# Will this change to a Trainium2 kernel pass its check?

The kernel runs 3 model parts in a row (tinystar, lstm, stablelm) on the 8 cores of one Trainium2 chip. It is written with Tile and Bass and kept as a source tree under src/, which a build step joins into one file. The check builds it, runs it in the instruction-level simulator with the race detector on, and compares the outputs with a reference. The source before the change passes.

## The change

~~~diff
--- a/src/duet.py
+++ b/src/duet.py
@@ -40,21 +40,21 @@
     def pieces(self):
         low, high = (0, 1), (2, 3)
         return (
-            (self.pump(2), self.second_drive, self.own_inputs(0), self.by_step(2), self.by_step(3), self.drive(1, low)),
-            (self.pump(2), self.own_inputs(1), self.drive(1, high), self.turn(5)),
-            (self.pump(2), self.project(0), self.first_rows, self.by_step(4), self.by_step(5), self.drive(2, low)),
-            (self.pump(2), self.own_inputs(2), self.drive(2, high), self.statistics, self.turn(5)),
-            (self.pump(2), self.by_step(6), self.by_step(7), self.drive(3, low), self.turned),
-            (self.pump(2), self.own_inputs(3), self.drive(3, high), self.qkv(0), self.turn(3)),
-            (self.pump(2), self.project(1), self.qkv(1)),
-            (self.pump(2), self.project(2), self.qkv(2), self.rotate),
+            (self.pump(2), self.second_drive, self.own_inputs(0), self.turn(3)),
+            (self.pump(2), self.by_step(2), self.by_step(3), self.own_inputs(1), self.drive(1, low), self.drive(1, high), self.turn(1)),
+            (self.pump(2), self.by_step(4), self.project(0), self.first_rows, self.turn(4)),
+            (self.pump(2), self.by_step(5), self.own_inputs(2), self.drive(2, low), self.drive(2, high), self.statistics, self.turn(1)),
+            (self.pump(2), self.turned, self.by_step(6), self.qkv(0), self.turn(1)),
+            (self.pump(2), self.by_step(7), self.own_inputs(3), self.drive(3, low), self.drive(3, high), self.turn(1)),
+            (self.pump(2), self.project(1), self.qkv(1), self.turn(1)),
+            (self.pump(2), self.project(2), self.qkv(2), self.rotate, self.turn(1)),
         )
     def sends(self):
         ls, sl, gather = self.ls, self.sl, self.exchange.gather
         inputs = lambda n: lambda: start.send_inputs(ls, self.exchange, n)
         rows = lambda i: lambda: self.outputs.rows(self.exchange, ls, i)
         tokens = lambda: self.outputs.tokens(self.exchange, ls)
-        return ((inputs(4),), (inputs(5),), (lambda: gather(sl.x[:], ls.first[:]), inputs(6)), (inputs(7),), (rows(0),), (), (rows(1),),
+        return ((inputs(2), inputs(3)), (inputs(4),), (lambda: gather(sl.x[:], ls.first[:]), inputs(5)), (inputs(6),), (inputs(7), rows(0)), (), (rows(1),),
                 (rows(2), tokens))
     def run(self, x, outputs):
         self.outputs = outputs
--- a/src/lstm/config.py
+++ b/src/lstm/config.py
@@ -5,5 +5,5 @@
 GATES = (0, 1, 3, 2)
 IN, FORGET, OUT, CELL = range(4)
 PITCH = 256
-EARLY = 4
+EARLY = 2
 
--- a/src/lstm/start.py
+++ b/src/lstm/start.py
@@ -21,9 +21,9 @@
         s.done(s.dve, p.y0, arena.pairs[3])
         s.done(s.pe, p.y0, c.ident, arena.pairs[3])
     for n in range(EARLY):
-        send_inputs(p, exchange, n, hold=n == 1)
-def send_inputs(p, exchange, n, hold=False):
-    exchange.gather(p.xt[n][:], p.xsend[:, n].rearrange("p f b -> p (f b)"), hold=hold)
+        send_inputs(p, exchange, n)
+def send_inputs(p, exchange, n):
+    exchange.gather(p.xt[n][:], p.xsend[:, n].rearrange("p f b -> p (f b)"))
 def start_state(lanes, arena, c, p):
     nc = lanes.nc
     with Section(lanes, "start_state") as s:
--- a/src/stablelm/heads.py
+++ b/src/stablelm/heads.py
@@ -18,12 +18,13 @@
             i = k % 4
             norm.scale(s, lane, p.ht[:, k, :], ps[:, i * P:(i + 1) * P], p.vec[:, k:k + 1], p.vec[:, KT + k:KT + k + 1])
         s.give(6 + h, lane)
+        s.give(p.ht.name, lane)
         s.done(lane, p.ht, p.vec, arena.pairs[3])
     s.done(s.pe, p.xn, c.ident, arena.pairs[3])
 def project(s, arena, c, p, n):
     nc = s.lanes.nc
     bank, cols = 6 + n % 2, slice(n * OWN, (n + 1) * OWN)
-    s.claim(s.pe, bank)
+    s.claim(s.pe, bank, p.ht.name)
     ps = arena.bank(bank)[:, 0:OWN]
     for k in range(KT):
         nc.tensor.matmul(ps, lhsT=p.ht[:, k, :], rhs=p.w[n][:, k, :], start=k == 0, stop=False)
~~~

## Review

No result has been printed yet. The change reorders the pieces in src/duet.py, drops EARLY from 4 to 2, removes a hold and adds a give and claim on p.ht.name. Which files make up src/?

~~~text
$ wc -l src/*
    1 src/NAME
  206 src/build.py
   38 src/common/arena.py
   33 src/common/consts.py
   17 src/common/exchange.py
   15 src/common/moves.py
   29 src/common/norm.py
   67 src/common/order.py
   42 src/common/stream.py
    6 src/common/types.py
    7 src/common/warm.py
  111 src/duet.py
   60 src/lstm/cell.py
    8 src/lstm/config.py
   18 src/lstm/load.py
   31 src/lstm/plan.py
   32 src/lstm/project.py
   41 src/lstm/start.py
   25 src/lstm/steps.py
    9 src/main.py
   25 src/outputs.py
   53 src/schedule.py
  123 src/stablelm/attend.py
   10 src/stablelm/config.py
   87 src/stablelm/heads.py
   28 src/stablelm/keys.py
   41 src/stablelm/load.py
   15 src/stablelm/output.py
   50 src/stablelm/plan.py
  161 src/tinystar/attend.py
   14 src/tinystar/config.py
   72 src/tinystar/ffn.py
   17 src/tinystar/layers.py
   45 src/tinystar/load.py
   41 src/tinystar/plan.py
   66 src/tinystar/project.py
   57 src/tinystar/start.py
 1701 total
~~~

The listing shows 37 entries under src/, with src/duet.py at 111 lines and src/common/order.py at 67. How do pieces, sends, pump, turn and run in src/duet.py fit together, and in which order are they executed?

~~~text
$ cat -n src/duet.py | sed -n '1,80p'
1	from src.common import norm
2	from src.common.order import Section
3	from src.common.types import Act
4	from src.lstm import cell, project, start, steps
5	from src.stablelm import attend, heads, load, output
6	class Duet:
7	    def __init__(self, lanes, arena, c, ls, sl, keys, stream, exchange):
8	        self.lanes, self.arena, self.c, self.ls, self.sl, self.stream, self.exchange = lanes, arena, c, ls, sl, stream, exchange
9	        self.keys = keys
10	        self.own = [lanes.dma(f"own{i}") for i in range(5)]
11	    def turn(self, n):
12	        return lambda s: self.keys.turn(s, n)
13	    def pump(self, n):
14	        return lambda s: self.stream.pump(s, n)
15	    def drive(self, i, quarters, step=(0, 1)):
16	        return lambda s: cell.drive(s, self.arena, self.c, self.ls, i, quarters, step)
17	    def second_drive(self, s):
18	        s.pe.wait(s.dve, s.dve.n)
19	        self.drive(0, range(4), (1,))(s)
20	    def by_step(self, n):
21	        return lambda s: s.give(("inputs", n // 2), s.dve, cell.by_step(s, s.dve, self.ls, n // 2, n % 2))
22	    def own_inputs(self, i):
23	        def piece(s):
24	            s.sp.wait(s.dve, s.dve.n)
25	            project.own_columns(s, self.c, self.ls, i, self.own[i])
26	        return piece
27	    def project(self, i):
28	        return lambda s: project.pair(s, self.arena, self.c, self.ls, i, 7)
29	    def first_rows(self, s):
30	        project.first_rows(s, self.arena, self.c, self.ls, 6)
31	    def statistics(self, s):
32	        heads.statistics(s, self.sl)
33	        load.own_input(s, self.c, self.sl, self.own[4])
34	    def turned(self, s):
35	        heads.turned(s, self.arena, self.c, self.sl)
36	    def qkv(self, part):
37	        return lambda s: heads.project(s, self.arena, self.c, self.sl, part)
38	    def rotate(self, s):
39	        heads.rotate(s, self.sl)
40	    def pieces(self):
41	        low, high = (0, 1), (2, 3)
42	        return (
43	            (self.pump(2), self.second_drive, self.own_inputs(0), self.by_step(2), self.by_step(3), self.drive(1, low)),
44	            (self.pump(2), self.own_inputs(1), self.drive(1, high), self.turn(5)),
45	            (self.pump(2), self.project(0), self.first_rows, self.by_step(4), self.by_step(5), self.drive(2, low)),
46	            (self.pump(2), self.own_inputs(2), self.drive(2, high), self.statistics, self.turn(5)),
47	            (self.pump(2), self.by_step(6), self.by_step(7), self.drive(3, low), self.turned),
48	            (self.pump(2), self.own_inputs(3), self.drive(3, high), self.qkv(0), self.turn(3)),
49	            (self.pump(2), self.project(1), self.qkv(1)),
50	            (self.pump(2), self.project(2), self.qkv(2), self.rotate),
51	        )
52	    def sends(self):
53	        ls, sl, gather = self.ls, self.sl, self.exchange.gather
54	        inputs = lambda n: lambda: start.send_inputs(ls, self.exchange, n)
55	        rows = lambda i: lambda: self.outputs.rows(self.exchange, ls, i)
56	        tokens = lambda: self.outputs.tokens(self.exchange, ls)
57	        return ((inputs(4),), (inputs(5),), (lambda: gather(sl.x[:], ls.first[:]), inputs(6)), (inputs(7),), (rows(0),), (), (rows(1),),
58	                (rows(2), tokens))
59	    def run(self, x, outputs):
60	        self.outputs = outputs
61	        lanes, arena, c, ls, sl = self.lanes, self.arena, self.c, self.ls, self.sl
62	        start.turned(lanes, arena, c, ls, x, self.exchange)
63	        with Section(lanes, "wait") as s:
64	            self.keys.turn(s, 4)
65	        start.start_state(lanes, arena, c, ls)
66	        for n, (pieces, sends) in enumerate(zip(self.pieces(), self.sends())):
67	            steps.run(lanes, arena, c, ls, n, self.exchange, self.turn(5), pieces, sends)
68	            if n == 3:
69	                norm.power(lanes, c, sl, self.exchange.cc.last_trigger)
70	        with Section(lanes, "queries") as s:
71	            s.act.mark(lanes.nc.scalar.activation(c.spark[:], c.minus_half[:], Act.Exp))
72	            s.done(s.act, c.spark, c.minus_half)
73	            self.stream.pump(s, len(self.stream.loads) - self.stream.sent)
74	            heads.spread(s, self.arena, self.c, self.sl)
75	        self.decode()
76	        outputs.rows(self.exchange, ls, 3)
77	        outputs.store_tokens()
78	        for i in range(4):
79	            outputs.store_rows(i)
80	        for half in range(2):
~~~

src/duet.py lines 40 to 69 show steps.run taking n, a turn(5), one piece tuple and one send tuple for each step, after start.turned and start.start_state. How does src/lstm/steps.py place the pieces and sends around the step's own exchange?

~~~text
$ cat -n src/lstm/steps.py | sed -n '1,25p'
1	from src.common.order import Section
2	from src.lstm import cell
3	def run(lanes, arena, c, p, n, exchange, wait, pieces, after):
4	    i, t = divmod(n, 2)
5	    with Section(lanes, f"step{n}") as s:
6	        if n == 0:
7	            state = p.h0t
8	            first, ready = cell.back(s, arena, p, 0, 0, state)
9	            wait(s)
10	            ready, _ = (cell.by_step(s, s.dve, p, 0, k) for k in range(2))
11	            s.pe.wait(s.dve, ready)
12	            cell.drive(s, arena, c, p, 0, range(4), (0,))
13	            first = ready = s.pe.n
14	            s.done(s.pe, state)
15	        else:
16	            state = p.state[(n - 1) // 2]
17	            first, ready = cell.back(s, arena, p, i, t, state[:, (n - 1) % 2])
18	            s.hand(s.pe, state)
19	        cell.advance(s, arena, p, i, t, ready)
20	        s.sp.wait(s.pe, first)
21	        for piece in pieces:
22	            piece(s)
23	    exchange.gather(p.state[i][:, t], p.send[t][:])
24	    for piece in after:
25	        piece()
~~~

How do claim, give, done, wait and mark in src/common/order.py turn into semaphore waits?

~~~text
$ cat -n src/common/order.py | sed -n '1,67p'
1	class Lane:
2	    def __init__(self, engine, sem):
3	        self.engine, self.sem, self.n, self.seen = engine, sem, 0, {}
4	    def mark(self, inst, by=1):
5	        inst.then_inc(self.sem, by)
6	        self.n += by
7	        return self.n
8	    def wait(self, other, n):
9	        if n > self.seen.get(other, 0):
10	            self.engine.wait_ge(other.sem, n)
11	            self.seen[other] = n
12	    def wait_self(self):
13	        self.wait(self, self.n)
14	class Lanes:
15	    def __init__(self, tc):
16	        nc = tc.nc
17	        self.tc, self.nc = tc, nc
18	        self.pe = Lane(nc.tensor, tc.alloc_semaphore("lane_pe"))
19	        self.act = Lane(nc.scalar, tc.alloc_semaphore("lane_act"))
20	        self.dve = Lane(nc.vector, tc.alloc_semaphore("lane_dve"))
21	        self.pool = Lane(nc.gpsimd, tc.alloc_semaphore("lane_pool"))
22	        self.sp = Lane(nc.sync, None)
23	        self.dmas = []
24	    def dma(self, name):
25	        lane = Lane(None, self.tc.alloc_semaphore(name))
26	        self.dmas.append(lane)
27	        return lane
28	class Section:
29	    def __init__(self, lanes, name):
30	        self.lanes, self.name, self.keys, self.credits, self.arrivals = lanes, name, {}, {}, {}
31	        self.ends, self.hands = {}, []
32	        self.pe, self.act, self.dve, self.pool, self.sp = lanes.pe, lanes.act, lanes.dve, lanes.pool, lanes.sp
33	    def _all(self):
34	        return [self.pe, self.act, self.dve, self.pool, self.sp, *self.lanes.dmas]
35	    def __enter__(self):
36	        for lane in self._all():
37	            lane.n, lane.seen = 0, {}
38	        self.guard = self.lanes.tc.tile_critical(name=self.name, done=self.keys)
39	        self.guard.__enter__()
40	        return self
41	    def done(self, lane, *tensors):
42	        self.ends.setdefault(lane, {}).update((t.name, t) for t in tensors)
43	    def hand(self, lane, *tensors, skip=0):
44	        self.hands.append((lane, lane.n + skip, tensors))
45	    def give(self, what, lane, n=None):
46	        self.credits.setdefault(what, []).append((lane, lane.n if n is None else n))
47	    def claim(self, lane, *what):
48	        for one in what:
49	            for other, n in self.credits.pop(one, ()):
50	                lane.wait(other, n)
51	    def arrived(self, lane, tensor):
52	        for dma, n in self.arrivals.get(tensor.name, ()):
53	            lane.wait(dma, n)
54	    def load(self, lane, out, in_, *tensors, engine=None, run=None):
55	        cap = {"max_dma_last_dim": run} if run else {}
56	        n = lane.mark((engine or self.lanes.nc.sync).dma_start(out=out, in_=in_, **cap), 16)
57	        if tensors:
58	            self.done(lane, *tensors)
59	        return n
60	    def __exit__(self, *args):
61	        if args[0] is None:
62	            for lane, n, tensors in self.hands:
63	                self.keys.setdefault((lane.sem, min(n, lane.n)), []).extend(t[:] for t in tensors)
64	            for lane in self._all():
65	                if lane.n:
66	                    self.keys.setdefault((lane.sem, lane.n), []).extend(t[:] for t in self.ends.get(lane, {}).values())
67	        return self.guard.__exit__(*args)
~~~

src/lstm/steps.py line 20 makes the sync engine wait for the pe count in first before the pieces (in step 0 the count after cell.drive, later the first one of cell.back), and line 23 sends the gather after the section; src/common/order.py clears counts per section at line 37 and keys done tensors by count. What do back, by_step, drive and advance in src/lstm/cell.py read, write, claim and give?

~~~text
$ cat -n src/lstm/cell.py | sed -n '1,60p'
1	from src.common import moves
2	from src.common.types import P, Act, Alu
3	from src.lstm.config import CELL, FORGET, FT, IN, KT, OUT, PITCH, SEQS
4	def gates_of(arena, i):
5	    return arena.bank(2 * (i % 2), 2)
6	def fold(s, p):
7	    both = p.w_in[:, 0:2, :]
8	    s.dve.mark(s.lanes.nc.vector.tensor_tensor(both, both, p.w_in[:, FT:KT, :], Alu.add))
9	    s.done(s.dve, p.w_in)
10	def by_step(s, lane, p, i, t):
11	    src = p.xt[2 * i + t]
12	    view = src[:].rearrange("p r (f b) -> p f b r", f=FT)
13	    n = moves.copy(s, lane, p.xs[i][:, t].rearrange("p f (b r) -> p f b r", r=8), view)
14	    s.done(lane, p.xs[i], src)
15	    return n
16	def drive(s, arena, c, p, i, quarters, steps=(0, 1)):
17	    nc, gates = s.lanes.nc, gates_of(arena, i)
18	    s.claim(s.pe, ("inputs", i), ("gates", i % 2))
19	    for q in quarters:
20	        out = gates[:, q * PITCH + steps[0] * SEQS:q * PITCH + (steps[-1] + 1) * SEQS]
21	        for k in range(FT):
22	            nc.tensor.matmul(out, lhsT=p.w_in[:, k, q * P:(q + 1) * P], rhs=p.xs[i][:, steps[0]:steps[-1] + 1, k, :], start=i > 0 and q % 2 == 0 and k == 0, stop=False,
23	                             skip_group_check=True)
24	        last = nc.tensor.matmul(out, lhsT=p.b_in[:, q * P:(q + 1) * P], rhs=c.ones[:, 0:len(steps) * SEQS], start=False, stop=False,
25	                                skip_group_check=True)
26	    s.pe.mark(last)
27	    s.done(s.pe, p.w_in, p.b_in, p.xs[i], c.ones, arena.pairs[i % 2])
28	def back(s, arena, p, i, t, state):
29	    nc, gates = s.lanes.nc, gates_of(arena, i)
30	    for q in (IN, FORGET, OUT, CELL):
31	        at = q * PITCH + t * SEQS
32	        for k in range(KT):
33	            last = nc.tensor.matmul(gates[:, at:at + SEQS], lhsT=p.w_back[:, k, q * P:(q + 1) * P], rhs=state[:, k, :], start=i + t == 0 and q % 2 == 0 and k == 0,
34	                                    stop=k == KT - 1, skip_group_check=True)
35	            if q == IN and k == 0:
36	                first = s.pe.mark(last)
37	    s.done(s.pe, p.w_back, arena.pairs[i % 2])
38	    return first, s.pe.mark(last)
39	def advance(s, arena, p, i, t, ready):
40	    nc, gates = s.lanes.nc, gates_of(arena, i)
41	    view = gates.rearrange("p (q n) -> p q n", n=PITCH)[:, :, t * SEQS:(t + 1) * SEQS]
42	    old, new = p.cell[t], p.cell[1 - t]
43	    s.act.wait(s.pe, ready)
44	    sig = s.act.mark(nc.scalar.activation(p.gate[:, 0:3, :], view[:, 0:3, :], Act.Sigmoid))
45	    tan = s.act.mark(nc.scalar.activation(p.gate[:, CELL, :], view[:, CELL, :], Act.Tanh))
46	    s.give(("gates", i % 2), s.act, tan)
47	    s.hand(s.act, arena.pairs[i % 2])
48	    s.dve.wait(s.act, sig)
49	    s.dve.mark(nc.vector.tensor_tensor(p.prod[:, 1, :], p.gate[:, FORGET, :], old[:], Alu.mult))
50	    s.dve.wait(s.act, tan)
51	    s.dve.mark(nc.vector.tensor_tensor(p.prod[:, 0, :], p.gate[:, IN, :], p.gate[:, CELL, :], Alu.mult))
52	    s.dve.wait_self()
53	    n = s.dve.mark(nc.vector.tensor_tensor(new[:], p.prod[:, 0, :], p.prod[:, 1, :], Alu.add))
54	    s.act.wait(s.dve, n)
55	    n = s.act.mark(nc.scalar.activation(p.prod[:, 0, :], new[:], Act.Tanh))
56	    s.dve.wait(s.act, n)
57	    s.hand(s.act, p.gate, p.prod, new)
58	    s.dve.mark(nc.vector.tensor_tensor(p.send[t][:], p.gate[:, OUT, :], p.prod[:, 0, :], Alu.mult))
59	    s.hand(s.dve, p.send[t])
60	    s.hand(s.dve, p.gate, p.prod, *p.cell, skip=1)
~~~

src/common/order.py lines 36 and 37 reset every lane count on entry to a section, and lines 45 to 50 pair a give with a later claim by key. The diff lets turned and project share a key, so what do the functions of src/stablelm/heads.py claim and give now?

~~~text
$ cat -n src/stablelm/heads.py | sed -n '1,80p'
1	from src.common import moves, norm
2	from src.common.types import P, Alu, Axis
3	from src.stablelm.config import BATCH, E, EPS, GROUPS, HEADS, KT, OWN, PER, ROT
4	def halves(p):
5	    x = p.x[:].rearrange("b r n -> b (r n)")
6	    return [x[:, h * 512:(h + 1) * 512] for h in range(2)]
7	def statistics(s, p):
8	    norm.stats(s, halves(p), p, EPS)
9	    s.done(s.dve, p.x)
10	def turned(s, arena, c, p):
11	    ready = [norm.centre(s, p.xn[:, h * 512:(h + 1) * 512], x, p) for h, x in enumerate(halves(p))]
12	    s.done(s.dve, p.mv, p.rstd, p.xn, p.x)
13	    for h, lane in enumerate((s.dve, s.act)):
14	        ps = arena.bank16(6 + h)
15	        n = norm.turn(s, c, 6 + h, ps, [p.xn[:, k * P:(k + 1) * P] for k in range(4 * h, 4 * h + 4)], ready[h])
16	        lane.wait(s.pe, n)
17	        for k in (*range(4 * h, 4 * h + 4), *range(8 + 4 * h, 12 + 4 * h)):
18	            i = k % 4
19	            norm.scale(s, lane, p.ht[:, k, :], ps[:, i * P:(i + 1) * P], p.vec[:, k:k + 1], p.vec[:, KT + k:KT + k + 1])
20	        s.give(6 + h, lane)
21	        s.done(lane, p.ht, p.vec, arena.pairs[3])
22	    s.done(s.pe, p.xn, c.ident, arena.pairs[3])
23	def project(s, arena, c, p, n):
24	    nc = s.lanes.nc
25	    bank, cols = 6 + n % 2, slice(n * OWN, (n + 1) * OWN)
26	    s.claim(s.pe, bank)
27	    ps = arena.bank(bank)[:, 0:OWN]
28	    for k in range(KT):
29	        nc.tensor.matmul(ps, lhsT=p.ht[:, k, :], rhs=p.w[n][:, k, :], start=k == 0, stop=False)
30	    k = s.pe.mark(nc.tensor.matmul(ps, lhsT=c.ones[:, 0:P], rhs=p.bias[:, cols], start=False, stop=True))
31	    s.give(p.w[n].name, s.pe, k)
32	    lane = s.dve if n % 2 else s.act
33	    s.give(bank, lane, moves.copy_after(s, lane, p.qkv[:, cols], ps, (s.pe, k)))
34	    s.done(s.pe, p.ht, p.w[n], p.bias, c.ones, arena.pairs[3])
35	    s.done(lane, p.qkv, arena.pairs[3])
36	def rotate(s, p):
37	    nc = s.lanes.nc
38	    x = p.qkv[:, 0:2 * OWN].rearrange("p (h t r) -> p h t r", h=2 * HEADS, r=ROT)[:, :, 0:2, :]
39	    a, b = (p.rot[:, i, :].rearrange("p (h t r) -> p h t r", t=2, r=ROT) for i in range(2))
40	    s.dve.mark(nc.vector.tensor_tensor(a, x, p.cs[:, 0:2, :].unsqueeze(1).to_broadcast([P, 2 * HEADS, 2, ROT]), Alu.mult))
41	    for t in range(2):
42	        one = p.cs[:, 2 + t:3 + t, :].to_broadcast([P, 2 * HEADS, ROT])
43	        s.dve.mark(nc.vector.tensor_tensor(b[:, :, t, :], x[:, :, 1 - t, :], one, Alu.mult))
44	    s.dve.wait_self()
45	    n = s.dve.mark(nc.vector.tensor_tensor(x, a, b, Alu.add))
46	    s.dve.wait_self()
47	    q, k = p.qkv[:, 0:OWN], p.qkv[:, OWN:2 * OWN]
48	    s.dve.mark(nc.vector.tensor_tensor(k, q, k, Alu.mult))
49	    s.dve.wait_self()
50	    s.dve.mark(nc.vector.tensor_reduce(p.stat[:, 7, :], k.rearrange("p (h e) -> p h e", e=E), axis=Axis.X, op=Alu.add))
51	    s.act.wait(s.dve, n)
52	    for t in range(2):
53	        moves.copy(s, s.act, p.qd[:, :, t * E:(t + 1) * E], q.rearrange("p (h e) -> p h e", e=E))
54	    s.done(s.dve, p.qkv, p.rot, p.cs, p.stat)
55	    s.done(s.act, p.qkv, p.qd)
56	def regroup(s, p, ps, values, out, picks, rows=slice(0, P)):
57	    nc, n = s.lanes.nc, rows.stop - rows.start
58	    spread = p.conv[:, picks, 0:n].rearrange("p (c j) -> p c j", j=PER)
59	    cols = n // PER
60	    first = rows.start // PER
61	    wide = values[:, first:first + cols].unsqueeze(2).to_broadcast([P, cols, PER])
62	    k = s.dve.mark(nc.vector.tensor_tensor(spread, wide, p.place[:].unsqueeze(1).to_broadcast([P, cols, PER]), Alu.mult))
63	    s.pe.wait(s.dve, k)
64	    k = s.pe.mark(nc.tensor.matmul(ps[rows, 0:GROUPS], lhsT=p.conv[:, picks, 0:n], rhs=p.quarter[:], start=True, stop=True))
65	    k = moves.copy_after(s, s.dve, out[rows], ps[rows, 0:GROUPS], (s.pe, k))
66	    s.done(s.pe, p.conv, p.quarter)
67	    s.done(s.dve, p.conv, p.place, p.stat)
68	    return k
69	def spread(s, arena, c, p):
70	    nc = s.lanes.nc
71	    n = s.dve.mark(nc.vector.memset(p.qx[:], 0.0))
72	    for u, lane in enumerate((s.dve, s.act)):
73	        ps = arena.bank16(6 + u)
74	        s.claim(s.pe, 6 + u)
75	        lane.wait(s.pe, moves.turn(s, c, ps, [p.qd[:, 2 * u + i, :] for i in range(2)]))
76	        lane.wait(s.dve, n)
77	        src = ps[:, 0:2 * P].rearrange("p (h b) -> p h b", b=BATCH)
78	        out = p.qx[:].rearrange("p (h s) b -> p s h b", s=2)
79	        for t in range(2):
80	            rows = slice(t * E, (t + 1) * E)
~~~

src/lstm/steps.py line 23 calls exchange.gather after each step section, and the diff drops the hold argument from the gather in src/lstm/start.py. What does src/common/exchange.py do with hold, and which order does it give to the gathers?

~~~text
$ cat -n src/common/exchange.py | sed -n '1,17p'
1	from src.common.types import GROUPS
2	class Exchange:
3	    def __init__(self, tc, sems, buffers):
4	        self.tc, self.used = tc, 0
5	        self.open = tc.collective(replica_groups=GROUPS, shared_outs=buffers, sems=sems)
6	    def __enter__(self):
7	        self.cc = self.open.__enter__()
8	        return self
9	    def __exit__(self, *args):
10	        if args[0] is None:
11	            assert self.used == len(self.cc.sems), f"{self.used} sends"
12	        return self.open.__exit__(*args)
13	    def gather(self, every, mine, pattern="R p f -> S p R f", hold=False):
14	        sem = self.cc.sems[self.used]
15	        self.used += 1
16	        inc = self.cc.remote_dma_broadcast_einops(every, mine, remote_sem=sem, repeat=pattern)
17	        self.cc.wait_inc(sem, inc, acquire=[every], block_collective=hold)
~~~

src/common/exchange.py line 14 takes a semaphore per gather and line 17 passes hold as block_collective; src/stablelm/heads.py line 29 reads p.w[n] without an arrived call, and the diff moves qkv(0) from step 5 to step 4. Which loads go into the stream, and in what order, in src/schedule.py?

~~~text
$ cat -n src/schedule.py | sed -n '1,53p'
1	from src.common.arena import Arena
2	from src.common.consts import Consts
3	from src.common.exchange import Exchange
4	from src.common.order import Lanes, Section
5	from src.common.stream import Stream
6	from src.duet import Duet
7	from src.outputs import Outputs
8	from src.lstm import load as lstm_load
9	from src.lstm.config import STEPS
10	from src.lstm.plan import Plan as LstmPlan
11	from src.stablelm import load as stablelm_load
12	from src.stablelm.keys import Keys
13	from src.stablelm.plan import Plan as StablelmPlan
14	from src.tinystar import layers as tinystar
15	from src.tinystar import load as tinystar_load
16	from src.tinystar.plan import Plan as TinystarPlan
17	SENDS = 2 + STEPS + STEPS + 1 + 1 + STEPS // 2 + 2 + 2
18	def all_loads(ins, c, ts, ls, sl):
19	    first, second = tinystar_load.loads(ins, ts, 0), tinystar_load.loads(ins, ts, 1)
20	    halves = stablelm_load.cache(sl.keys, ins["stablelm_k_past"], 2)
21	    keys = [halves[i:i + 2] for i in range(0, len(halves), 2)]
22	    values = stablelm_load.cache(sl.values, ins["stablelm_v_past"], 2)
23	    w_q, w_k, w_v, w_o = stablelm_load.weights(ins, sl)
24	    slots = ts.slots.tensors
25	    for load in values[12:14]:
26	        load.over(sl.w[2])
27	    w_back, w_in, h0a, h0b, c0, *rest = lstm_load.loads(ins, c, ls)
28	    start = [c0.over(slots[6]), *rest, w_v.over(slots[6]), h0a.over(slots[0]), w_q.over(slots[0]), h0b.over(slots[1]), w_k.over(slots[1])]
29	    wkv, w_q1, w_o1 = second[:3]
30	    return [*first, wkv, *keys[0], w_q1, w_o1, *keys[1], *second[3:9], w_back, w_in, *keys[2], *keys[3], *second[9:], *keys[4], *start,
31	            *(half for pair in keys[5:] for half in pair), *values, w_o]
32	def run(tc, ins, outs):
33	    nc = tc.nc
34	    arena, lanes = Arena(nc), Lanes(tc)
35	    ts, ls, sl = TinystarPlan(arena), LstmPlan(arena), StablelmPlan(arena)
36	    c = Consts(lanes, arena)
37	    outputs = Outputs(nc, outs, c.pid)
38	    stream = Stream(lanes)
39	    stream.add(all_loads(ins, c, ts, ls, sl))
40	    keys = Keys(arena, c, sl)
41	    buffers = [*(t[:] for t in (*ts.kvall, *ls.xt, *ls.state, sl.x, *sl.mixall, *sl.y2all)), *outputs.buffers()]
42	    vectors = lanes.dma("sl_vectors")
43	    with Exchange(tc, SENDS, buffers) as exchange:
44	        def between():
45	            with Section(lanes, "sl_small") as s:
46	                stablelm_load.small(s, ins, sl, vectors)
47	        def before_last():
48	            with Section(lanes, "sl_columns") as s:
49	                stablelm_load.columns(s, arena, c, sl, 4)
50	        tinystar.run(lanes, arena, c, ts, stream, exchange, ins, between, before_last, keys)
51	        Duet(lanes, arena, c, ls, sl, keys, stream, exchange).run(ts.x, outputs)
52	    for half in range(2):
53	        outputs.store_last(sl.y2all[half], half)
~~~

src/schedule.py lines 28 to 31 put lstm start loads, w_v, w_q and w_k ahead of the single halves of keys[5:]. src/stablelm/heads.py line 29 reads p.ht and p.w[n]. Where are these tiles placed, and which of them share memory, in src/stablelm/plan.py?

~~~text
$ cat -n src/stablelm/plan.py | sed -n '1,50p'
1	from src.common.types import BF16, F32, P
2	from src.stablelm.config import BATCH, CHUNK, GROUPS, HALF, HEADS, KT, OWN, PER, ROT, RUN
3	KB = 1024
4	VALUES = (("ring", 18 * KB), ("ring", 27 * KB), ("ring", 36 * KB), ("ring", 45 * KB), ("raw", 0), ("ring", 0), ("ring", 54 * KB), ("raw", 8 * KB))
5	class Plan:
6	    def __init__(self, arena):
7	        const = arena.region("const", skip=14 * KB + 512)
8	        self.rows = const.take("sl_rows", [2 * KT, P], BF16)
9	        self.vec = const.take("sl_vec", [P, 2 * KT], F32)
10	        self.bias = const.take("sl_bias", [1, 3 * OWN], BF16)
11	        self.cs16 = const.take("sl_cs16", [P, 4, ROT], BF16)
12	        self.cs = const.take("sl_cs", [P, 4, ROT], F32)
13	        self.stack = const.take("sl_stack", [P, OWN // HEADS], BF16)
14	        self.place = const.take("sl_place", [P, PER], F32)
15	        self.quarter = const.take("sl_quarter", [P, GROUPS], F32)
16	        self.w = [arena.region("ring", skip=skip * KB).take(f"sl_w{n}", [P, KT, OWN], BF16) for n, skip in (("q", 0), ("k", 9), ("v", 54))]
17	        self.w_o = arena.region("ring", skip=9 * KB).take("sl_w_o", [P, KT, OWN], BF16)
18	        keys = arena.region("keys")
19	        self.keys = [keys.take(f"sl_k{i}", [P, CHUNK, RUN], BF16) for i in range(BATCH // CHUNK)]
20	        self.values = [arena.region(name, skip=skip).take(f"sl_v{i}", [P, CHUNK, RUN], BF16) for i, (name, skip) in enumerate(VALUES)]
21	        early = arena.region("act")
22	        self.x = early.take("sl_x", [P, 8, P], BF16)
23	        self.xown = early.take("sl_xown", [P, OWN], BF16)
24	        self.st = early.take("sl_st", [P, 2, 6], F32)
25	        self.mv = early.take("sl_mv", [P, 2], F32)
26	        self.rstd = early.take("sl_rstd", [P, 1], F32)
27	        self.stat = early.take("sl_stat", [P, 8, GROUPS], F32)
28	        early = arena.region("act", skip=3 * KB)
29	        self.qkv = early.take("sl_qkv", [P, 3 * OWN], F32)
30	        self.rot = early.take("sl_rot", [P, 2, 8 * 2 * ROT], F32)
31	        self.qd = early.take("sl_qd", [P, HEADS, P], BF16)
32	        self.qx = early.take("sl_qx", [P, 8, BATCH], BF16)
33	        self.y2all = [arena.region("act", skip=8 * KB).take(f"sl_y2all{i}", [P, 8, OWN], BF16) for i in range(2)]
34	        self.xn = arena.region("act", skip=43904).take("sl_xn", [P, HALF], BF16)
35	        late = arena.region("act", skip=12 * KB)
36	        self.quarters = late.take("sl_quarters", [P, GROUPS, P], F32)
37	        self.turned = late.take("sl_turned", [P, GROUPS, P], F32)
38	        self.back = late.take("sl_back", [P, GROUPS, P], BF16)
39	        self.weights = late.take("sl_weights", [P, GROUPS, P], BF16)
40	        self.px = [late.take(f"sl_px{g}", [P, 2, 8, PER], BF16) for g in range(GROUPS - 1)]
41	        self.px.append(arena.region("act", skip=43904).take("sl_px3", [P, 2, 8, PER], BF16))
42	        self.ht = arena.region("act", skip=26112).take("sl_ht", [P, KT, P], BF16)
43	        late = arena.region("act", skip=26112)
44	        self.m1 = late.take("sl_m1", [P, HEADS, P], BF16)
45	        self.mix32 = late.take("sl_mix32", [P, OWN], F32)
46	        self.mixb = late.take("sl_mixb", [P, OWN], BF16)
47	        self.mixt = [late.take(f"sl_mixt{i}", [P, 2, P // 2], BF16) for i in range(2)]
48	        self.y2 = late.take("sl_y2", [P, OWN], BF16)
49	        self.conv = late.take("sl_conv", [P, 2, P], F32)
50	        self.mixall = [late.take(f"sl_mixall{i}", [P, 8, 2, P // 2], BF16) for i in range(2)]
~~~

src/lstm/start.py gathers p.xsend[:, n] into p.xt[n], now later for n of 2 and 3. Where are xt, xs, xsend, state and xown placed, and do they share memory, in src/lstm/plan.py?

~~~text
$ cat -n src/lstm/plan.py | sed -n '1,31p'
1	from src.common.types import BF16, F32, P
2	from src.lstm.config import FT, HID, KT, PER, SEQS, STEPS
3	class Plan:
4	    def __init__(self, arena):
5	        early = arena.region("act", skip=3072)
6	        self.xt = [early.take(f"ls_xt{n}", [P, 8, FT * PER], BF16) for n in range(STEPS)]
7	        act = arena.region("act", skip=12 * 1024)
8	        self.state = [act.take(f"ls_state{i}", [P, 2, KT, SEQS], BF16) for i in range(4)]
9	        self.h0t = act.take("ls_h0t", [P, KT, SEQS], BF16)
10	        self.xs = [act.take(f"ls_xs{i}", [P, 2, FT, SEQS], BF16) for i in range(4)]
11	        self.xown = act.take("ls_xown", [P, STEPS, SEQS], BF16)
12	        self.send = [act.take(f"ls_send{i}", [P, SEQS], BF16) for i in range(2)]
13	        self.cell = [act.take(f"ls_cell{i}", [P, SEQS], F32) for i in range(2)]
14	        self.gate = act.take("ls_gate", [P, 4, SEQS], F32)
15	        self.prod = act.take("ls_prod", [P, 2, SEQS], F32)
16	        self.xsend = act.take("ls_xsend", [P, STEPS, FT, PER], BF16)
17	        self.yt = act.take("ls_yt", [P, 2, SEQS], BF16)
18	        self.y1 = [act.take(f"ls_y1{i}", [SEQS, 2, P], BF16) for i in range(4)]
19	        self.y0 = arena.region("act", skip=46080).take("y0", [P, FT * P], BF16)
20	        const = arena.region("const", skip=11 * 1024)
21	        self.w_own = const.take("ls_w_own", [P, KT, P], BF16)
22	        self.b_in = const.take("ls_b_in", [1, 4 * P], BF16)
23	        self.b_own = const.take("ls_b_own", [P, 1], F32)
24	        raw = arena.region("raw")
25	        self.w_in = raw.take("ls_w_in", [P, KT, 4 * P], BF16)
26	        self.w_back = raw.take("ls_w_back", [P, KT, 4 * P], BF16)
27	        self.h0 = [arena.region("ring", skip=(8 + 9 * i) * 1024).take(f"ls_h0{i}", [SEQS, HID // 2], BF16) for i in range(2)]
28	        late = arena.region("ring", skip=62 * 1024)
29	        self.c0 = late.take("ls_c0", [SEQS, P], BF16)
30	        self.b_row = late.take("ls_b_row", [1, P], BF16)
31	        self.first = late.take("ls_first", [P, P], BF16)
~~~

src/stablelm/plan.py shows sl_qkv at act offset 3 KB, where src/lstm/plan.py puts ls_xt from 3072, and sl_ht at 26112 in the act region, like ls_xt and ls_state. Which values have FT, KT, SEQS and PER in the config files?

~~~text
$ grep -rnE '^[A-Z_, 0-9]+ = ' src
src/main.py:2:EIGHT = ("core_a", "core_b", "hbm")
src/tinystar/config.py:1:LAYERS = 2
src/tinystar/config.py:2:TOKENS, D, HEADS, E, FFN = 1024, 768, 12, 64, 3072
src/tinystar/config.py:3:KT = D // 128
src/tinystar/config.py:4:EPS = 1e-5
src/tinystar/config.py:5:SCALE = 0.125
src/tinystar/config.py:6:NEG = -1e30
src/tinystar/config.py:7:JT = 8
src/tinystar/config.py:8:HALF = D // 2
src/tinystar/config.py:9:GROUPS, PER = 3, 4
src/tinystar/config.py:10:ROWS = 32
src/tinystar/config.py:11:G_A, B_A, G_M, B_M, B_UP, B_Q, B_KV = 0, 6, 12, 18, 24, 48, 60
src/tinystar/config.py:12:VECTORS = 61
src/tinystar/ffn.py:7:UP_BANKS = (4, 5, 0, 1, 4, 5)
src/tinystar/attend.py:6:PASS = (3, 1, 2, 0)
src/schedule.py:17:SENDS = 2 + STEPS + STEPS + 1 + 1 + STEPS // 2 + 2 + 2
src/common/arena.py:2:KB = 1024
src/common/arena.py:3:SIZES = {F32: 4, BF16: 2, U8: 1}
src/common/arena.py:4:REGIONS = {
src/common/arena.py:11:END = 160 * KB + 47616
src/common/stream.py:1:RING = 10
src/common/types.py:2:F32, BF16, U8 = mybir.dt.float32, mybir.dt.bfloat16, mybir.dt.uint8
src/common/types.py:4:CORES = 8
src/common/types.py:5:P = 128
src/common/types.py:6:GROUPS = [list(range(CORES))]
src/lstm/config.py:1:STEPS, SEQS, HID = 8, 96, 1024
src/lstm/config.py:2:KT = HID // 128
src/lstm/config.py:3:FT = 6
src/lstm/config.py:4:FIRST_I, PER = 32, 12
src/lstm/config.py:5:GATES = (0, 1, 3, 2)
src/lstm/config.py:6:IN, FORGET, OUT, CELL = range(4)
src/lstm/config.py:7:PITCH = 256
src/lstm/config.py:8:EARLY = 4
src/build.py:13:SRC = Path(__file__).resolve().parent
src/build.py:14:NAME = (SRC / "NAME").read_text().strip()
src/build.py:15:FUNCS = (ast.FunctionDef, ast.AsyncFunctionDef, ast.Lambda)
src/build.py:16:COMPS = (ast.ListComp, ast.SetComp, ast.DictComp, ast.GeneratorExp)
src/build.py:155:LOADED = {}
src/stablelm/config.py:1:BATCH, D, HEADS, E, PAST = 128, 2048, 4, 64, 128
src/stablelm/config.py:2:HALF = D // 2
(51 lines in all)
~~~

FT is 6 and PER 12, so each ls_xt takes 8 * 6 * 12 * 2 = 1152 bytes per partition. Which tinystar tiles lie on the act bytes that xt[2], xt[3] and the states take later?

~~~text
$ cat -n src/tinystar/plan.py | sed -n '1,41p'
1	from src.common.stream import Slots
2	from src.common.types import BF16, F32, P
3	from src.tinystar.config import B_Q, D, E, FFN, GROUPS, JT, KT, LAYERS, VECTORS
4	class Plan:
5	    def __init__(self, arena):
6	        act = arena.region("act")
7	        self.x = [act.take(f"ts_x{h}", [P, D // 2], F32) for h in range(2)]
8	        self.kvall = [act.take("ts_kvall0", [P, 8, P], BF16)]
9	        self.wkv = [act.take("ts_wkv0", [P, KT, P], BF16)]
10	        act = arena.region("act", skip=12 * 1024)
11	        self.kvall.append(act.take("ts_kvall1", [P, 8, P], BF16))
12	        self.wkv.append(act.take("ts_wkv1", [P, KT, P], BF16))
13	        self.xn = act.take("ts_xn", [P, D], BF16)
14	        self.ht = act.take("ts_ht", [P, KT, P], BF16)
15	        self.qt = act.take("ts_qt", [P, GROUPS, 512], BF16)
16	        self.kt = act.take("ts_kt", [P, JT, P], BF16)
17	        self.kv = act.take("ts_kv", [P, P], BF16)
18	        self.vrow = act.take("ts_vrow", [P, JT, P], BF16)
19	        self.vt = act.take("ts_vt", [P, JT, E], BF16)
20	        self.st = act.take("ts_st", [P, 2, 6], F32)
21	        self.mv = act.take("ts_mv", [P, 2], F32)
22	        self.rstd = act.take("ts_rstd", [P, 1], F32)
23	        self.top = act.take("ts_top", [P, 12], BF16)
24	        self.pt = [act.take(f"ts_pt{i}", [P, 512], BF16) for i in range(4)]
25	        self.ones = act.take("ts_ones", [P, E], BF16)
26	        self.inv = act.take("ts_inv", [P, 4], F32)
27	        self.diag = act.take("ts_diag", [P, 4, P], BF16)
28	        self.wide = act.take("ts_wide", [E, 512], F32)
29	        self.mix = act.take("ts_mix", [P, KT, P], BF16)
30	        self.hid = act.take("ts_hid", [P, FFN // P, P], BF16)
31	        const = arena.region("const", skip=2048)
32	        self.mask = const.take("ts_mask", [P, 2 * P], BF16)
33	        late = arena.region("act", skip=43904)
34	        assert act.at <= late.at
35	        self.maskt = late.take("ts_maskt", [P, 2, P], BF16)
36	        self.rows = [const.take(f"ts_rows{l}", [1, 2 * D], BF16) for l in range(LAYERS)]
37	        self.vrows = [const.take(f"ts_vrows{l}", [VECTORS - B_Q, P], BF16) for l in range(LAYERS)]
38	        self.vec16 = [const.take(f"ts_vec16{l}", [P, B_Q], BF16) for l in range(LAYERS)]
39	        self.vec = [const.take(f"ts_vec{l}", [P, VECTORS], F32) for l in range(LAYERS)]
40	        ring = arena.region("ring")
41	        self.slots = Slots([ring.take(f"ts_w{i}", [P, 6, D], BF16) for i in range(7)])
~~~

src/tinystar/plan.py puts ts_x at act 0 to 3072, ts_kvall0 and ts_wkv0 from 3072, and ts_kvall1 at 12288 under ls_state0; the key rules of tile_critical remain unread. Does the changed kernel pass the check?

## Verdict

1. The change sends xt[2] and xt[3] after step 0, drops the hold on xt[1], moves drives, turns and qkv(0), and adds a claim on p.ht.name.
2. Hold: ls_state0 lies over ts_kvall1 at act 12288. cell.by_step(0) and by_step(1) run on dve before the multiply in advance that writes p.send[0], so the state gather follows those arrivals.
3. Inputs: xt[2] to xt[7] are each sent before the section that copies them. The input sends remain 8, now 2 + 6 instead of 4 + 4.
4. own_inputs(1), (2) and (3) follow their by_step copies and wait for s.dve.n. Drives 1, 2 and 3 use the gate pair that the current step does not use.
5. qkv(0): w_q precedes the halves of keys[5:] in the stream. The new claim waits for both ht writers; bank 6 is claimed. qkv(0) writes the first OWN columns of sl_qkv, from 3072 on, over bytes of xt[0], read in step 0. sl_ht at 26112 to 30208 lies over xs[0] and part of xs[1], read in steps 0 and 1.
6. Weighing most: the lost hold on xt[1], closed by data. Still open: tile_critical's key rules, likely harmless.

Forecast: passes.

## The check

~~~text
tile_stack_tinystar_lstm_stablelm.py: 35 modules, 1532 lines
Relative error of output 0 in the simulator: 4.693e-03
Relative error of output 1 in the simulator: 4.977e-03
Relative error of output 2 in the simulator: 6.113e-03
1 passed
~~~

## What the pass rests on

The changed kernel passed with output errors of 4.693e-03, 4.977e-03 and 6.113e-03, so the open question on tile_critical did not fire. Step 4 now holds both turned and qkv(0), so the claim on p.ht.name is the new wait for the act half of sl_ht. Does the check fail when that claim alone is taken away?

In step 4 heads.turned writes half of sl_ht on dve and half on act, and heads.project(0) reads all 16 slices on pe in the same section. The claim on bank 6 waits for dve, since turned gives bank 6 from dve at h = 0. The act half, slices 4 to 7 and 12 to 15, is covered by the claim on p.ht.name. Without it the matmuls should read those slices with no order against the act writes, over bytes that ls_xs0 and ls_xs1 held before.

~~~diff
--- a/src/stablelm/heads.py
+++ b/src/stablelm/heads.py
@@ -24,7 +24,7 @@
 def project(s, arena, c, p, n):
     nc = s.lanes.nc
     bank, cols = 6 + n % 2, slice(n * OWN, (n + 1) * OWN)
-    s.claim(s.pe, bank, p.ht.name)
+    s.claim(s.pe, bank)
     ps = arena.bank(bank)[:, 0:OWN]
     for k in range(KT):
         nc.tensor.matmul(ps, lhsT=p.ht[:, k, :], rhs=p.w[n][:, k, :], start=k == 0, stop=False)
~~~

The kernel should build and fail in the run: likely a data race on sl_ht between the act writes and the pe matmuls, or else a bad read of slices not yet written by act.

~~~text
tile_stack_tinystar_lstm_stablelm.py: 35 modules, 1532 lines
E   concourse.bass_interp.WorkerRaceCondition: Worker process crashed during simulation: 1 (exit code 1), 3 (exit code 1), 4 (exit code 1), 5 (exit code 1), 6 (exit code 1), 7 (exit code 1)
E   Worker 1 raised bass_rust.RaceCondition: Single-core race (core 0)
E   READ(timed_kernel/sl_ht_228) without proper synchronization with prior op WRITE(timed_kernel/sl_ht_228) which is Activation instruction #187, but this READ is only synchronized with Activation instructions through #186.
E   Prior Instruction I-2906 : ACT Activation wait:S[lane_pe]>=242 out=[dt.bfloat16@timed_kernel/sl_ht_228_set+512:[[2048, 128], [1, 128]]] in=[dt.bfloat16@banks67_set+1024:[[2048, 128], [1, 128]], dt.float32@timed_kernel/sl_vec_180_set+20:[[32, 128], [1, 1]], dt.float32@timed_kernel/sl_vec_180_set+4:[[32, 128], [1, 1]], 0] func=ActivationFunctionType.Identity  update:S[lane_act]++1 layer=timed_kernel
E   Current Instruction I-2920 :  PE Matmult out=[dt.float32@banks67_set:[[1024, 128], [1, 256]]] in=[dt.bfloat16@timed_kernel/sl_wq_187_set+1024:[[4096, 128], [1, 256]], dt.bfloat16@timed_kernel/sl_ht_228_set+512:[[2048, 128], [1, 128]]] start_tensor_calc=False stop_tensor_calc=False tile_size=(128, 128) tile_position=(0, 0)  layer=timed_kernel
E   Prior WRITE AP: PhysicalAccessPattern(ap=[[2048, 128], [1, 128]], offset=512, dtype=dt.bfloat16, dynamic_ap_info=None, memref='timed_kernel/sl_ht_228', memsetref='timed_kernel/sl_ht_228_set', shape_register=None, bass_ap=None)
E   Current READ AP: PhysicalAccessPattern(ap=[[2048, 128], [1, 128]], offset=512, dtype=dt.bfloat16, dynamic_ap_info=None, memref='timed_kernel/sl_ht_228', memsetref='timed_kernel/sl_ht_228_set', shape_register=None, bass_ap=None)
E   Shadow view of prior WRITE:1637
E   Shadow view of current READ:1637
E   Prior Instruction Traceback:
E     File "test_sim_stack_tinystar_lstm_stablelm.py", line 1161, in test_tile_stack_tinystar_lstm_stablelm
E       _rtest()
E     File "test_sim_stack_tinystar_lstm_stablelm.py", line 867, in test_tile_stack_tinystar_lstm_stablelm
E       _ret = tile_stack_tinystar_lstm_stablelm_kernel(tc, ins, outs)
E     File "src/main.py:9, in tile_stack_tinystar_lstm_stablelm_kernel
E       schedule__run(tc, ins, outs)
E     File "src/schedule.py:51, in schedule__run
E       duet__Duet(lanes, arena, c, ls, sl, keys, stream, exchange).run(ts.x, outputs)
E     File "src/duet.py:67, in run
E       lstm_steps__run(lanes, arena, c, ls, n, self.exchange, self.turn(5), pieces, sends)
E     File "src/lstm/steps.py:22, in lstm_steps__run
E       piece(s)
E     File "src/duet.py:35, in turned
E       stablelm_heads__turned(s, self.arena, self.c, self.sl)
E     File "src/stablelm/heads.py:19, in stablelm_heads__turned
E       common_norm__scale(s, lane, p.ht[:, k, :], ps[:, i * common_types__P:(i + 1) * common_types__P], p.vec[:, k:k + 1], p.vec[:, stablelm_config__KT + k:stablelm_config__KT + k + 1])
E     File "src/common/norm.py:29, in common_norm__scale
E       return lane.mark(nc.scalar.activation(out, ps, common_types__Act.Identity, bias=bias, scale=gain))
E   Current Instruction Traceback:
E     File "test_sim_stack_tinystar_lstm_stablelm.py", line 1161, in test_tile_stack_tinystar_lstm_stablelm
E       _rtest()
E     File "test_sim_stack_tinystar_lstm_stablelm.py", line 867, in test_tile_stack_tinystar_lstm_stablelm
E       _ret = tile_stack_tinystar_lstm_stablelm_kernel(tc, ins, outs)
E     File "src/main.py:9, in tile_stack_tinystar_lstm_stablelm_kernel
E       schedule__run(tc, ins, outs)
E     File "src/schedule.py:51, in schedule__run
E       duet__Duet(lanes, arena, c, ls, sl, keys, stream, exchange).run(ts.x, outputs)
E     File "src/duet.py:67, in run
E       lstm_steps__run(lanes, arena, c, ls, n, self.exchange, self.turn(5), pieces, sends)
E     File "src/lstm/steps.py:22, in lstm_steps__run
...
E     File "src/stablelm/heads.py:30, in stablelm_heads__project
E       nc.tensor.matmul(ps, lhsT=p.ht[:, k, :], rhs=p.w[n][:, k, :], start=k == 0, stop=False)
E   caused by RuntimeError: in instruction I-2920: OpDebugInfo(OpDebugInfoData { op_name: None, tensorizer_id: None, filename: Some("tile_stack_tinystar_lstm_stablelm.py"), lineno: Some(470), bass_funcname: Some("stablelm_heads__project"), kernel_name: Some("test_tile_stack_tinystar_lstm_stablelm:timed_kernel"), 
E   (The other workers' errors are in this exception's `raised`, and on stderr.)
1 failed
~~~

## Why

The change puts heads.turned and qkv(0) into one section, step 4. In src/stablelm/heads.py, turned writes sl_ht partly on dve and partly on act, and project reads it on pe. turned gives bank 6 from dve, so that claim brings no wait for act; the added claim on p.ht.name does, through lane_act. With that claim alone removed, the run ended in RaceCondition: a matmul read sl_ht at offset 512, written by Activation #187, but was synchronized with Activation only through #186. With it, the check passed. The runs do not isolate the dropped hold, the later sends or the moved drives and turns.

The read of act's half of sl_ht held across a section boundary before the change, held within one section with this claim, and failed there without it.

Read before the verdict: src/duet.py:1-80, src/lstm/steps.py:1-25, src/common/order.py:1-67, src/lstm/cell.py:1-60, src/stablelm/heads.py:1-80, src/common/exchange.py:1-17, src/schedule.py:1-53, src/stablelm/plan.py:1-50, src/lstm/plan.py:1-31, src/tinystar/plan.py:1-41.
